# Will this change to a Trainium2 kernel pass its check?

The kernel runs 3 model parts in a row (nomic, lumina, bloom560) on the 8 cores of one Trainium2 chip. It is written with Tile and Bass and kept as a source tree under src/, which a build step joins into one file. The check builds it, runs it in the instruction-level simulator with the race detector on, and compares the outputs with a reference. The source before the change passes.

## The change

~~~diff
--- a/src/common/norm.py
+++ b/src/common/norm.py
@@ -1,4 +1,4 @@
-from src.common.names import ADD, EXP, LN, MUL, POW, SQUARE
+from src.common.names import ADD, EXP, IDENT, LN, MUL, POW, SQUARE
 class Norm:
     def __init__(self, k, x, c, sq, ln, r, nb, width, group, eps, banks):
         self.k, self.x, self.c, self.sq, self.ln, self.r = k, x, c, sq, ln, r
@@ -29,6 +29,19 @@
         self.deviations(ready)
         for b in range(0, self.nb, self.group):
             self.squares_of(b)
+    def apply(self, ready, gain, bias, out):
+        k, half, done = self.k, self.nb // 2, {}
+        k.act.wait(self.summed)
+        for b0 in (0, half):
+            c = self.c[:, b0 : b0 + half, :]
+            t = k.dve.do([ready], k.nc.vector.tensor_tensor, c, c, self.r.unsqueeze(1).to_broadcast([128, half, self.width]), MUL)
+            for b in range(b0, b0 + half):
+                scale, shift = gain[:, b : b + 1], bias[:, b : b + 1]
+                if b == b0:
+                    done[b] = k.act.do([t], k.nc.scalar.activation, out[:, b, :], self.c[:, b, :], IDENT, scale=scale, bias=shift)
+                else:
+                    done[b] = k.dve.do([t, self.summed], k.nc.vector.tensor_scalar, out[:, b, :], self.c[:, b, :], scale, shift, MUL, ADD)
+        return done
     def rstd_by_pool(self):
         k = self.k
         moved = k.free[self.banks[1]] = k.dve.do([self.squares], k.nc.vector.tensor_scalar, self.ln, self.var, 1.0 / (self.nb * 128), self.eps, MUL, ADD)
--- a/src/lumina/oproj.py
+++ b/src/lumina/oproj.py
@@ -36,8 +36,12 @@
             w.release(done)
         if o:
             norm.add(o - 1, xb[:, o - 1, :], cast)
-        ready = k.free[b] = dve.do([done], nc.vector.scalar_tensor_tensor, x[:, o, :], k.bank(b)[:, 0:OWN], gate[:, o : o + 1], xT[:, o % 6, :], MUL, ADD)
-        cast = act.do([ready], nc.scalar.copy, xb[:, o, :], x[:, o, :])
+        add = lambda out: dve.do([done], nc.vector.scalar_tensor_tensor, out, k.bank(b)[:, 0:OWN], gate[:, o : o + 1], xT[:, o % 6, :], MUL, ADD)
+        if o == KB - 1:
+            cast = add(xb[:, o, :])
+        ready = k.free[b] = add(x[:, o, :])
+        if o < KB - 1:
+            cast = act.do([ready], nc.scalar.copy, xb[:, o, :], x[:, o, :])
     norm.add(KB - 1, xb[:, KB - 1, :], cast)
     norm.center(ready)
     k.act.do([], nc.scalar.copy, k.at("b_x16")[:], x[:, 0:8, 0:16])
--- a/src/nomic/ffn.py
+++ b/src/nomic/ffn.py
@@ -1,5 +1,5 @@
 from src.common.linear import Weights, project
-from src.common.names import ADD, IDENT, MUL
+from src.common.names import ADD
 from src.common.norm import Norm
 from src.common.swiglu import SwiGLU
 from src.lumina import fold
@@ -11,6 +11,7 @@
     ffn = SwiGLU(k, "n", xb, k.t["n_xb"], Weights(k, "n_gate", 3, 2, 1024), Weights(k, "n_up", 3, 2, 1024), KB, FB, OWN, GROUP)
     for f in range(0, FB, GROUP):
         ffn.step(f)
+    nc.scalar.preload_act_table_set(k.EXP_LN)
     act.wait(pe.now)
     fold.take(k)
     w = Weights(k, "n_down", 3, 8, 256)
@@ -28,15 +29,14 @@
         if o:
             norm.add(o - 1, xb[:, o - 1, :], cast)
         fold.fold(k, o)
-        ready = k.free[b] = dve.do([done], nc.vector.scalar_tensor_tensor, x[:, o, :], k.bank(b)[:, 0:OWN], bias[:, o : o + 1], x[:, o, :], ADD, ADD)
-        cast = act.do([ready], nc.scalar.copy, xb[:, o, :], x[:, o, :])
+        add = lambda out: dve.do([done, k.t["n_res"]], nc.vector.scalar_tensor_tensor, out, k.bank(b)[:, 0:OWN], bias[:, o : o + 1], x[:, o, :], ADD, ADD)
+        if o == KB - 1:
+            cast = add(xb[:, o, :])
+        ready = k.free[b] = add(x[:, o, :])
+        if o < KB - 1:
+            cast = act.do([ready], nc.scalar.copy, xb[:, o, :], x[:, o, :])
     norm.add(KB - 1, xb[:, KB - 1, :], cast)
     norm.center(ready)
     fold.bias(k, 0)
-    dve.wait(norm.rstd())
-    y0T, gain, bias = k.at("n_y0T"), k.vec("nomic_g_m"), k.vec("nomic_b_m")
-    k.t["n_y0T"] = {}
-    for b in range(KB):
-        scaled = dve.tick(nc.vector.scalar_tensor_tensor(x[:, b, :], norm.c[:, b, :], gain[:, b : b + 1], norm.r, MUL, MUL))
-        k.t["n_y0T"][b] = act.do([scaled], nc.scalar.activation, y0T[:, b, :], x[:, b, :], IDENT, bias=bias[:, b : b + 1])
+    k.t["n_y0T"] = norm.apply(norm.rstd(), k.vec("nomic_g_m"), k.vec("nomic_b_m"), k.at("n_y0T"))
 
--- a/src/nomic/oproj.py
+++ b/src/nomic/oproj.py
@@ -1,5 +1,5 @@
 from src.common.linear import Weights, project
-from src.common.names import ADD, IDENT, MUL
+from src.common.names import ADD, MUL
 from src.common.norm import Norm
 from src.common.warm import warm
 from src.nomic.config import EPS, KB, OWN
@@ -19,16 +19,16 @@
             w.release(done)
         if o:
             norm.add(o - 1, xb[:, o - 1, :], cast)
+        if o == KB - 1:
+            cast = dve.do([done], nc.vector.tensor_tensor, xb[:, o, :], k.bank(b)[:, 0:OWN], ownT[:, o, :], ADD)
         ready = k.free[b] = dve.do([done], nc.vector.tensor_tensor, x[:, o, :], k.bank(b)[:, 0:OWN], ownT[:, o, :], ADD)
-        cast = act.do([ready], nc.scalar.copy, xb[:, o, :], x[:, o, :])
+        if o < KB - 1:
+            cast = act.do([ready], nc.scalar.copy, xb[:, o, :], x[:, o, :])
     norm.add(KB - 1, xb[:, KB - 1, :], cast)
     norm.center(ready)
     warm(k, 7, 4)
-    dve.wait(norm.rstd())
-    act.wait(norm.summed)
-    gain, bias = k.vec("nomic_g_a"), k.vec("nomic_b_a")
-    k.t["n_xb"] = {}
+    gain = k.vec("nomic_g_a")
+    k.t["n_xb"] = norm.apply(norm.rstd(), gain, k.vec("nomic_b_a"), xb)
     for b in range(KB):
-        scaled = dve.tick(nc.vector.scalar_tensor_tensor(x[:, b, :], norm.c[:, b, :], gain[:, b : b + 1], norm.r, MUL, MUL))
-        k.t["n_xb"][b] = act.do([scaled], nc.scalar.activation, xb[:, b, :], x[:, b, :], IDENT, bias=bias[:, b : b + 1])
+        k.t["n_res"] = k.pool.do([*k.t["n_xb"].values(), k.pool.now], nc.gpsimd.tensor_scalar, x[:, b, :], norm.c[:, b, :], gain[:, b : b + 1], None, MUL)
 
--- a/src/schedule.py
+++ b/src/schedule.py
@@ -35,18 +35,18 @@
         mod.product(k, 5)
     ex.send("mod", k.at("l_own")[:])
     with section(k, "nomic_tail"):
+        k.nc.scalar.preload_act_table_set(k.EXP_LN)
         heads.clear_max(k)
         l_inputs.tables(k)
         warm(k, 7, 2)
         oproj.run(k)
         ffn.run(k)
-        k.nc.scalar.preload_act_table_set(k.EXP_LN)
         z.run(k)
     ex.send("z", k.at("l_z")[:].rearrange("p b c -> p (b c)"))
     with section(k, "nomic_rows"):
         fold.split_bias(k)
         output.run(k)
-        warm(k, 5, 4)
+        warm(k, 5, 12)
     store_own_y0(k)
 def lumina(k, ex):
     with section(k, "lumina_qkv"):
~~~

## Review

The change adds Norm.apply in src/common/norm.py and moves the residual write of x to the pool engine in src/nomic/oproj.py. This read is to show how Norm sets summed, squares, rstd and its tiles c, r and ln before the change.

~~~text
$ cat -n src/common/norm.py | sed -n '1,80p'
1	from src.common.names import ADD, EXP, LN, MUL, POW, SQUARE
2	class Norm:
3	    def __init__(self, k, x, c, sq, ln, r, nb, width, group, eps, banks):
4	        self.k, self.x, self.c, self.sq, self.ln, self.r = k, x, c, sq, ln, r
5	        self.nb, self.width, self.group, self.eps = nb, width, group, eps
6	        self.banks = banks
7	        self.sum, self.var = (k.bank(b)[:, 0:width] for b in banks)
8	    def add(self, b, xb, ticket):
9	        k = self.k
10	        k.pe.wait(ticket, k.free[self.banks[0]] if b == 0 else None)
11	        inst = k.nc.tensor.matmul(self.sum, k.ones, xb, start=b == 0, stop=b == self.nb - 1)
12	        self.summed = k.pe.tick(inst)
13	    def deviations(self, ready):
14	        k, n, g = self.k, self.nb * 128, self.group
15	        k.dve.wait(ready, self.summed)
16	        self.centered, self.squared = {}, {}
17	        for b in range(0, self.nb, g):
18	            mean = self.sum.unsqueeze(1).to_broadcast([128, g, self.width])
19	            self.centered[b] = k.dve.tick(k.nc.vector.scalar_tensor_tensor(self.c[:, b : b + g, :], mean, -1.0 / n, self.x[:, b : b + g, :], MUL, ADD))
20	            self.squared[b] = k.act.do([self.centered[b]], k.nc.scalar.activation, self.sq[:, b : b + g, :], self.c[:, b : b + g, :], SQUARE)
21	        k.free[self.banks[0]] = self.centered[b]
22	    def squares_of(self, b):
23	        k = self.k
24	        k.pe.wait(self.squared[b], k.free[self.banks[1]] if b == 0 else None)
25	        for i in range(b, b + self.group):
26	            inst = k.nc.tensor.matmul(self.var, k.ones, self.sq[:, i, :], start=i == 0, stop=i == self.nb - 1)
27	        self.squares = k.pe.tick(inst)
28	    def center(self, ready):
29	        self.deviations(ready)
30	        for b in range(0, self.nb, self.group):
31	            self.squares_of(b)
32	    def rstd_by_pool(self):
33	        k = self.k
34	        moved = k.free[self.banks[1]] = k.dve.do([self.squares], k.nc.vector.tensor_scalar, self.ln, self.var, 1.0 / (self.nb * 128), self.eps, MUL, ADD)
35	        return k.pool.do([moved, k.pool.now], k.nc.gpsimd.tensor_tensor, self.r, self.ln, k.at("eps")[:, 2:3].to_broadcast([128, self.width]), POW)
36	    def rstd(self):
37	        k = self.k
38	        k.act.wait(self.squares)
39	        done = k.act.tick(k.nc.scalar.activation(self.ln, self.var, LN, scale=1.0 / (self.nb * 128), bias=k.eps[self.eps]))
40	        k.free[self.banks[1]] = done
41	        k.act.wait(done)
42	        return k.act.tick(k.nc.scalar.activation(self.r, self.ln, EXP, scale=-0.5))
~~~

norm.py shows deviations issuing a DVE write of c per group, SQUARE on the activation engine into sq, and rstd ending with an activation EXP into r. This read is to show which tiles src/nomic/oproj.py passes to Norm and which waits precede its residual and cast writes.

~~~text
$ cat -n src/nomic/oproj.py | sed -n '1,40p'
1	from src.common.linear import Weights, project
2	from src.common.names import ADD, IDENT, MUL
3	from src.common.norm import Norm
4	from src.common.warm import warm
5	from src.nomic.config import EPS, KB, OWN
6	def run(k):
7	    nc, pe, act, dve = k.nc, k.pe, k.act, k.dve
8	    recv, ownT, x, xb = k.at("n_recv"), k.at("n_ownT"), k.at("n_res"), k.at("n_xb")
9	    w = Weights(k, "n_o", 1, 8, 256)
10	    rhs = lambda i: recv[:, i // 2 :: 4, (i % 2) * 80 : (i % 2) * 80 + 80]
11	    norm = Norm(k, x, k.at("n_c"), k.at("n_sq"), k.at("n_ln")[:], k.at("n_r")[:], KB, OWN, 2, EPS, (2, 3))
12	    for o in range(KB):
13	        if o % 2 == 0:
14	            w.take()
15	        b = o % 2
16	        pe.wait(k.free[b])
17	        done = pe.tick(project(k, k.bank(b)[:, 0:OWN], w, o % 2 * 128, rhs, 8))
18	        if o % 2:
19	            w.release(done)
20	        if o:
21	            norm.add(o - 1, xb[:, o - 1, :], cast)
22	        ready = k.free[b] = dve.do([done], nc.vector.tensor_tensor, x[:, o, :], k.bank(b)[:, 0:OWN], ownT[:, o, :], ADD)
23	        cast = act.do([ready], nc.scalar.copy, xb[:, o, :], x[:, o, :])
24	    norm.add(KB - 1, xb[:, KB - 1, :], cast)
25	    norm.center(ready)
26	    warm(k, 7, 4)
27	    dve.wait(norm.rstd())
28	    act.wait(norm.summed)
29	    gain, bias = k.vec("nomic_g_a"), k.vec("nomic_b_a")
30	    k.t["n_xb"] = {}
31	    for b in range(KB):
32	        scaled = dve.tick(nc.vector.scalar_tensor_tensor(x[:, b, :], norm.c[:, b, :], gain[:, b : b + 1], norm.r, MUL, MUL))
33	        k.t["n_xb"][b] = act.do([scaled], nc.scalar.activation, xb[:, b, :], x[:, b, :], IDENT, bias=bias[:, b : b + 1])
~~~

norm.py's tiles are constructor arguments, so their placement is not shown there. This read is to show which tiles src/nomic/ffn.py passes to Norm, and how n_xb, x and n_y0T are read and written there.

~~~text
$ cat -n src/nomic/ffn.py | sed -n '1,60p'
1	from src.common.linear import Weights, project
2	from src.common.names import ADD, IDENT, MUL
3	from src.common.norm import Norm
4	from src.common.swiglu import SwiGLU
5	from src.lumina import fold
6	from src.nomic.config import EPS, FB, KB, OWN
7	GROUP = 3
8	def run(k):
9	    nc, pe, act, dve = k.nc, k.pe, k.act, k.dve
10	    x, xb = k.at("n_res"), k.at("n_xb")
11	    ffn = SwiGLU(k, "n", xb, k.t["n_xb"], Weights(k, "n_gate", 3, 2, 1024), Weights(k, "n_up", 3, 2, 1024), KB, FB, OWN, GROUP)
12	    for f in range(0, FB, GROUP):
13	        ffn.step(f)
14	    act.wait(pe.now)
15	    fold.take(k)
16	    w = Weights(k, "n_down", 3, 8, 256)
17	    bias = k.vec("nomic_b_a")
18	    norm = Norm(k, x, k.at("n_c"), k.at("n_sq"), k.at("n_ln")[:], k.at("n_r")[:], KB, OWN, 2, EPS, (2, 3))
19	    pe.wait(*ffn.done.values())
20	    for o in range(KB):
21	        if o % 2 == 0:
22	            w.take()
23	        b = o % 2
24	        pe.wait(k.free[b])
25	        done = pe.tick(project(k, k.bank(b)[:, 0:OWN], w, o % 2 * 128, lambda i: ffn.hid[:, i, :], FB))
26	        if o % 2:
27	            w.release(done)
28	        if o:
29	            norm.add(o - 1, xb[:, o - 1, :], cast)
30	        fold.fold(k, o)
31	        ready = k.free[b] = dve.do([done], nc.vector.scalar_tensor_tensor, x[:, o, :], k.bank(b)[:, 0:OWN], bias[:, o : o + 1], x[:, o, :], ADD, ADD)
32	        cast = act.do([ready], nc.scalar.copy, xb[:, o, :], x[:, o, :])
33	    norm.add(KB - 1, xb[:, KB - 1, :], cast)
34	    norm.center(ready)
35	    fold.bias(k, 0)
36	    dve.wait(norm.rstd())
37	    y0T, gain, bias = k.at("n_y0T"), k.vec("nomic_g_m"), k.vec("nomic_b_m")
38	    k.t["n_y0T"] = {}
39	    for b in range(KB):
40	        scaled = dve.tick(nc.vector.scalar_tensor_tensor(x[:, b, :], norm.c[:, b, :], gain[:, b : b + 1], norm.r, MUL, MUL))
41	        k.t["n_y0T"][b] = act.do([scaled], nc.scalar.activation, y0T[:, b, :], x[:, b, :], IDENT, bias=bias[:, b : b + 1])
~~~

nomic/oproj.py passes n_res, n_c, n_sq, n_ln and n_r with banks 2 and 3 to Norm, and n_xb block by block to norm.add. Hazards to decide: pool writes n_res while the FFN adds, apply rewrites n_c, DVE writes n_xb block KB-1, table sets. How does Core set its engines?

~~~text
$ cat -n src/common/core.py | sed -n '1,60p'
1	from src.common import consts
2	from src.common.arena import Arena
3	from src.common.lanes import Lane
4	from src.common.plan import KEPT, ONCE, SLOTS
5	from src.common.stream import Stream
6	class Core:
7	    EXP_LN, EXP_TANH = "natural_log_exp_and_others", "exp_and_others"
8	    def __init__(self, tc, ins, outs, base, plan):
9	        nc = tc.nc
10	        self.tc, self.nc, self.ins, self.outs = tc, nc, ins, outs
11	        self.marks, self.section = {}, None
12	        self.pe, self.act, self.dve, self.pool, self.sp = (
13	            Lane(tc, e, n) for e, n in ((nc.tensor, "pe"), (nc.scalar, "act"), (nc.vector, "dve"), (nc.gpsimd, "pool"), (nc.sync, "sp"))
14	        )
15	        self.arena = Arena(nc, base, plan)
16	        self.at, self.bank, self.free = self.arena.at, self.arena.bank, self.arena.bank_free
17	        self.stream = Stream(self, SLOTS, KEPT, ONCE)
18	        self.t = {}
19	    @property
20	    def ident(self):
21	        return self.at("ident")[:]
22	    @property
23	    def ones(self):
24	        return self.at("ones")[:]
25	    @property
26	    def eps(self):
27	        return {e: self.at("eps")[:, i : i + 1] for i, e in enumerate((1e-5, 1e-6))}
28	    def vec(self, name):
29	        return consts.vec(self, name)
~~~

The tiles n_res, n_xb, n_c, n_r and n_y0T are reached through k.at. This grep is to show every line in src that names them, with placement, readers and writers.

~~~text
$ grep -rnE 'n_res|n_xb|"n_c"|n_sq|"n_ln"|"n_r"|n_y0T' src
src/nomic/output.py:5:    y0T, y0 = k.at("n_y0T"), k.at("n_y0")
src/nomic/output.py:9:        pe.wait(k.t["n_y0T"][KB - 1], k.free[b])
src/nomic/plan.py:13:        attn["n_pT0"].at, ("n_res", (128, KB, OWN), F32), ("n_ln", (128, OWN), F32), ("n_r", (128, OWN), F32), ("n_y0T", (128, KB, OWN), BF),
src/nomic/plan.py:14:        ("n_c", (128, KB, OWN), F32), ("n_sq", (128, KB, OWN), BF), ("n_xb", (128, KB, OWN), BF),
src/nomic/ffn.py:10:    x, xb = k.at("n_res"), k.at("n_xb")
src/nomic/ffn.py:11:    ffn = SwiGLU(k, "n", xb, k.t["n_xb"], Weights(k, "n_gate", 3, 2, 1024), Weights(k, "n_up", 3, 2, 1024), KB, FB, OWN, GROUP)
src/nomic/ffn.py:18:    norm = Norm(k, x, k.at("n_c"), k.at("n_sq"), k.at("n_ln")[:], k.at("n_r")[:], KB, OWN, 2, EPS, (2, 3))
src/nomic/ffn.py:37:    y0T, gain, bias = k.at("n_y0T"), k.vec("nomic_g_m"), k.vec("nomic_b_m")
src/nomic/ffn.py:38:    k.t["n_y0T"] = {}
src/nomic/ffn.py:41:        k.t["n_y0T"][b] = act.do([scaled], nc.scalar.activation, y0T[:, b, :], x[:, b, :], IDENT, bias=bias[:, b : b + 1])
src/nomic/oproj.py:8:    recv, ownT, x, xb = k.at("n_recv"), k.at("n_ownT"), k.at("n_res"), k.at("n_xb")
src/nomic/oproj.py:11:    norm = Norm(k, x, k.at("n_c"), k.at("n_sq"), k.at("n_ln")[:], k.at("n_r")[:], KB, OWN, 2, EPS, (2, 3))
src/nomic/oproj.py:30:    k.t["n_xb"] = {}
src/nomic/oproj.py:33:        k.t["n_xb"][b] = act.do([scaled], nc.scalar.activation, xb[:, b, :], x[:, b, :], IDENT, bias=bias[:, b : b + 1])
src/lumina/z.py:8:    y0T, xT = view(k.at("n_y0T")[:])[:, :, :, 0:64], k.at("l_xT")
src/lumina/z.py:11:        norm.add(b, y0T[:, b], k.t["n_y0T"][b])
src/lumina/z.py:13:            done = dve.do([k.t["n_y0T"][b]], nc.vector.tensor_copy, view(xT[:, b - 2 : b + 1, :]), y0T[:, b - 2 : b + 1])
~~~

The grep shows z.py line 13 copying three y0T blocks after one ticket, and output.py line 9 waiting only on block KB-1, while apply splits blocks over two engines. This read is to show every wait of z.run around these copies.

~~~text
$ cat -n src/lumina/z.py | sed -n '1,50p'
1	from src.common.names import MUL
2	from src.common.norm import Norm
3	from src.lumina import fold
4	from src.lumina.config import EPS, OWN
5	def run(k):
6	    nc, dve = k.nc, k.dve
7	    view = lambda ap: ap.rearrange("p b (h j) -> p b h j", h=2)
8	    y0T, xT = view(k.at("n_y0T")[:])[:, :, :, 0:64], k.at("l_xT")
9	    norm = Norm(k, xT, k.at("l_c6"), k.at("l_sq6"), k.at("l_ln")[:], k.at("l_r")[:], 6, OWN, 3, EPS, (0, 1))
10	    for b in range(6):
11	        norm.add(b, y0T[:, b], k.t["n_y0T"][b])
12	        if b % 3 == 2:
13	            done = dve.do([k.t["n_y0T"][b]], nc.vector.tensor_copy, view(xT[:, b - 2 : b + 1, :]), y0T[:, b - 2 : b + 1])
14	    norm.center(done)
15	    fold.bias(k, 1)
16	    dve.wait(norm.rstd())
17	    for b in (0, 3):
18	        dve.tick(nc.vector.tensor_tensor(k.at("l_z")[:, b : b + 3, :], norm.c[:, b : b + 3, :], norm.r.unsqueeze(1).to_broadcast([128, 3, OWN]), MUL))
~~~

z.py line 13 indexes blocks b-2 to b, so the value of KB and the half decide which blocks were written by the activation engine. This grep is to show KB and OWN.

~~~text
$ grep -rnE 'KB|OWN' src/nomic/config.py
8:KB = D // 128
13:OWN = 160
~~~

core.py builds each engine as a Lane from src/common/lanes.py, which has not been shown. This grep is to show the whole of Lane: wait, tick, do and now.

~~~text
$ grep -rnE . src/common/lanes.py
1:class Lane:
2:    def __init__(self, tc, engine, name):
3:        self.engine, self.name = engine, name
4:        self.sem, self.count, self.seen = tc.alloc_semaphore(name), 0, {}
5:    def tick(self, inst):
6:        inst.then_inc(self.sem, 1)
7:        self.count += 1
8:        return self, self.count
9:    def wait(self, *tickets):
10:        for ticket in tickets:
11:            source, count = ticket or (self, 0)
12:            if self.seen.get(source.name, 0) < count:
13:                self.engine.wait_ge(source.sem, count)
14:                self.seen[source.name] = count
15:    def do(self, tickets, call, *args, **kw):
16:        self.wait(*tickets)
17:        return self.tick(call(*args, **kw))
18:    @property
19:    def now(self):
20:        return self, self.count
21:class Load:
22:    def __init__(self, tc, name):
23:        self.sem, self.name, self.count = tc.alloc_semaphore(name), name, 0
24:    def tick(self, inst):
25:        inst.then_inc(self.sem, 16)
26:        self.count += 16
27:        return self, self.count
~~~

Lane.wait adds semaphore waits only for the given tickets, so within a section the ordering of DVE and ACT rests on them. For the copy of blocks 0 to 2, z.py line 13 waits only on block 2's ticket, which apply makes a DVE ticket, while block 0 is written by the activation engine: a likely race. Of the n_y0T tickets, output.py line 9 waits on that of block KB-1 alone. This read is to show whether output.run has other waits on the y0T blocks.

~~~text
$ cat -n src/nomic/output.py | sed -n '1,40p'
1	from src.common.names import BF
2	from src.nomic.config import KB
3	def run(k):
4	    nc, pe = k.nc, k.pe
5	    y0T, y0 = k.at("n_y0T"), k.at("n_y0")
6	    for h in range(2):
7	        b = 4 + h
8	        ps = k.bank(b, BF)[0:80, 0 : KB * 128].rearrange("p (b c) -> p b c", b=KB)
9	        pe.wait(k.t["n_y0T"][KB - 1], k.free[b])
10	        for i in range(KB):
11	            inst = nc.tensor.transpose(ps[:, i, :], y0T[:, i, 80 * h : 80 * h + 80], k.ident)
12	        done = pe.tick(inst)
13	        lane, copy = (k.act, nc.scalar.copy) if h else (k.dve, nc.vector.tensor_copy)
14	        lane.wait(done)
15	        k.free[b] = lane.tick(copy(y0[:, h, :], ps.rearrange("p b c -> p (b c)")))
~~~

output.py adds no wait for n_y0T blocks other than block KB-1, though its PE comes after z's adds. This grep is to show how SwiGLU waits on the n_xb tickets.

~~~text
$ grep -rnE . src/common/swiglu.py
1:from src.common.linear import project
2:from src.common.names import ADD, MUL, TANH
3:class SwiGLU:
4:    def __init__(self, k, prefix, x, ready, gate, up, nk, nf, width, group):
5:        self.k, self.x, self.ready, self.gate, self.up = k, x, ready, gate, up
6:        self.nk, self.nf, self.width, self.group = nk, nf, width, group
7:        self.hid = k.at(f"{prefix}_hid")
8:        self.tanh, self.silu = ([k.at(f"{prefix}_{n}{i}") for i in range(2)] for n in ("tanh", "silu"))
9:        self.done, self.tanh_free, self.silu_free = {}, {}, {}
10:    def step(self, f):
11:        k, nc, i = self.k, self.k.nc, f // self.group % 2
12:        g, w = min(self.group, self.nf - f), self.width
13:        ps = [k.bank(b + i)[:, 0 : g * w].rearrange("p (n c) -> p n c", n=g) for b in (4, 6)]
14:        done = []
15:        for j, (weights, bank) in enumerate(((self.gate, 4 + i), (self.up, 6 + i))):
16:            k.pe.wait(k.free[bank])
17:            for n in range(g):
18:                c = (f + n) * 128
19:                if c % weights.cc == 0:
20:                    weights.take()
21:                if f == 0 and n == 0 and j == 0:
22:                    for b in range(self.nk):
23:                        k.pe.wait(self.ready[b])
24:                        inst = nc.tensor.matmul(ps[j][:, n, :], weights.at(b, 0), self.x[:, b, :], start=b == 0, stop=b == self.nk - 1)
25:                else:
26:                    inst = project(k, ps[j][:, n, :], weights, c % weights.cc, lambda b: self.x[:, b, :], self.nk)
27:                if (c + 128) % weights.cc == 0:
28:                    weights.release(k.pe.tick(inst))
29:                    inst = None
30:            done.append(k.pe.tick(inst) if inst is not None else k.pe.now)
31:        tanh, silu = self.tanh[i][:, 0:g, :], self.silu[i][:, 0:g, :]
32:        k.act.wait(done[0], self.tanh_free.get(i))
33:        t = k.act.tick(nc.scalar.activation(tanh, ps[0], TANH, scale=0.5))
34:        k.dve.wait(t)
35:        s = k.dve.tick(nc.vector.scalar_tensor_tensor(silu, tanh, 1.0, ps[0], ADD, MUL))
36:        self.tanh_free[i] = k.free[4 + i] = s
37:        k.dve.wait(s, done[1])
38:        self.done[f] = k.free[6 + i] = k.dve.tick(nc.vector.scalar_tensor_tensor(self.hid[:, f : f + g, :], silu, 0.5, ps[1], MUL, MUL))
~~~

SwiGLU line 23 waits on each n_xb ticket, closing its PE reads. z.py line 13 remains the decisive line, where DVE reads y0T blocks 0 and 3 without waiting for their writes on the activation engine.

## Verdict

1. apply with KB = 6 gives half = 3: ACT writes n_y0T blocks 0 and 3, DVE writes 1, 2, 4 and 5. Before, ACT wrote all six in order, so a later ACT ticket covered earlier blocks.
2. z.py line 13 copies blocks b-2 to b on DVE after ticket b alone. Tickets 2 and 5 are now DVE's own. Lane.wait (lanes.py lines 9 to 14) waits only for the tickets given. DVE's last ACT ticket is rstd's, ahead of both IDENT writes; the DVE path from apply to line 13 adds none. Blocks 0 and 3 are read unordered with their ACT writes.
3. output.py line 9 waits on block 5 only, but z.py line 11 made PE wait for each block earlier: closed.
4. n_xb: swiglu.py line 23 waits per block; apply's writes follow summed. Closed.
5. n_res and n_c: pool waits for all n_xb tickets, and the FFN add waits for the last pool ticket before DVE rewrites either. Closed.
6. The in-place n_c multiply waits for rstd, which follows SQUARE on ACT. Closed.
7. Block 5 of n_xb in the FFN: the DVE write follows done, which follows the gate and up matmuls on PE. Closed.
8. Table-set insertion after the moved preloads was not opened; still open, weighed as small.
9. Step 2 weighs most: likely a data race on n_y0T.

Forecast: data race.

## The check

~~~text
tile_stack_nomic_lumina_bloom560.py: 45 modules, 1743 lines
E   concourse.bass_interp.WorkerRaceCondition: Worker process crashed during simulation: 1 (exit code 1), 2 (exit code 1), 3 (exit code 1), 4 (exit code 1), 5 (exit code 1), 6 (exit code 1), 7 (exit code 1), 8 (exit code 1)
E   Worker 1 raised bass_rust.RaceCondition: Single-core race (core 0)
E   READ(timed_kernel/n_y0T_2421) without proper synchronization with prior op WRITE(timed_kernel/n_y0T_2421) which is Activation instruction #147, but this READ is only synchronized with Activation instructions through #146.
E   Prior Instruction I-2425 : ACT Activation wait:S[dve]>=216 out=[dt.bfloat16@timed_kernel/n_y0T_2421_set:[[960, 128], [1, 160]]] in=[dt.float32@timed_kernel/n_c_1582_set:[[960, 128], [1, 160]], dt.float32@timed_kernel/table_672_set+30:[[128, 128], [1, 1]], dt.float32@timed_kernel/table_672_set+24:[[128, 128], [1, 1]], 0] func=ActivationFunctionType.Identity  update:S[act]++1 layer=timed_kernel
E   Current Instruction I-2446 : DVE TensorCopy out=[dt.bfloat16@timed_kernel/l_xT_2435_set:[[768, 128], [1, 384]]] in=[dt.bfloat16@timed_kernel/n_y0T_2421_set:[[960, 128], [80, 6], [1, 64]]]  update:S[dve]++1 layer=timed_kernel
E   Prior WRITE AP: PhysicalAccessPattern(ap=[[960, 128], [1, 160]], offset=0, dtype=dt.bfloat16, dynamic_ap_info=None, memref='timed_kernel/n_y0T_2421', memsetref='timed_kernel/n_y0T_2421_set', shape_register=None, bass_ap=None)
E   Current READ AP: PhysicalAccessPattern(ap=[[960, 128], [80, 6], [1, 64]], offset=0, dtype=dt.bfloat16, dynamic_ap_info=None, memref='timed_kernel/n_y0T_2421', memsetref='timed_kernel/n_y0T_2421_set', shape_register=None, bass_ap=None)
E   Shadow view of prior WRITE:1505
E   Shadow view of current READ:1528
E   Prior Instruction Traceback:
E     File "test_sim_stack_nomic_lumina_bloom560.py", line 1161, in test_tile_stack_nomic_lumina_bloom560
E       _rtest()
E     File "test_sim_stack_nomic_lumina_bloom560.py", line 867, in test_tile_stack_nomic_lumina_bloom560
E       _ret = tile_stack_nomic_lumina_bloom560_kernel(tc, ins, outs)
E     File "src/main.py:8, in tile_stack_nomic_lumina_bloom560_kernel
E       schedule__run(tc, ins, outs)
E     File "src/schedule.py:176, in schedule__run
E       schedule__nomic(k, ex)
E     File "src/schedule.py:43, in schedule__nomic
E       nomic_ffn__run(k)
E     File "src/nomic/ffn.py:41, in nomic_ffn__run
E       k.t["n_y0T"] = norm.apply(norm.rstd(), k.vec("nomic_g_m"), k.vec("nomic_b_m"), k.at("n_y0T"))
E     File "src/common/norm.py:41, in apply
E       done[b] = k.act.do([t], k.nc.scalar.activation, out[:, b, :], self.c[:, b, :], common_names__IDENT, scale=scale, bias=shift)
E     File "src/common/lanes.py:17, in do
E       return self.tick(call(*args, **kw))
E   Current Instruction Traceback:
E     File "test_sim_stack_nomic_lumina_bloom560.py", line 1161, in test_tile_stack_nomic_lumina_bloom560
E       _rtest()
E     File "test_sim_stack_nomic_lumina_bloom560.py", line 867, in test_tile_stack_nomic_lumina_bloom560
E       _ret = tile_stack_nomic_lumina_bloom560_kernel(tc, ins, outs)
E     File "src/main.py:8, in tile_stack_nomic_lumina_bloom560_kernel
E       schedule__run(tc, ins, outs)
E     File "src/schedule.py:176, in schedule__run
E       schedule__nomic(k, ex)
E     File "src/schedule.py:44, in schedule__nomic
E       lumina_z__run(k)
E     File "src/lumina/z.py:13, in lumina_z__run
E       done = dve.do([k.t["n_y0T"][b]], nc.vector.tensor_copy, view(xT[:, b - 2 : b + 1, :]), y0T[:, b - 2 : b + 1])
E     File "src/common/lanes.py:17, in do
E       return self.tick(call(*args, **kw))
E   caused by RuntimeError: in instruction I-2446: OpDebugInfo(OpDebugInfoData { op_name: None, tensorizer_id: None, filename: Some("tile_stack_nomic_lumina_bloom560.py"), lineno: Some(61), bass_funcname: Some("common_lanes__Lane.do"), kernel_name: Some("test_tile_stack_nomic_lumina_bloom560:timed_kernel"), 
E   (The other workers' errors are in this exception's `raised`, and on stderr.)
1 failed
~~~

## Finding the cause

The output shows DVE copy I-2446, from z.py line 13, reading n_y0T synchronized with activation instructions only through 146, while 147 writes block 0. This grep is to show where l_xb of the changed lumina/oproj.py lies and who touches it.

~~~text
$ grep -rnE 'l_xb|l_mT|"l_res"|l_xT|n_y0T' src
src/nomic/output.py:5:    y0T, y0 = k.at("n_y0T"), k.at("n_y0")
src/nomic/output.py:9:        pe.wait(k.t["n_y0T"][KB - 1], k.free[b])
src/nomic/plan.py:13:        attn["n_pT0"].at, ("n_res", (128, KB, OWN), F32), ("n_ln", (128, OWN), F32), ("n_r", (128, OWN), F32), ("n_y0T", (128, KB, OWN), BF),
src/nomic/ffn.py:41:    k.t["n_y0T"] = norm.apply(norm.rstd(), k.vec("nomic_g_m"), k.vec("nomic_b_m"), k.at("n_y0T"))
src/lumina/plan.py:8:        ("l_shift", (128, 12), BF), ("l_xT", (128, 6, OWN), BF), ("l_ln", (128, OWN), F32), ("l_r", (128, OWN), F32),
src/lumina/plan.py:23:        heads, ("l_res", (128, KB, OWN), F32), *((f"l_h{q}", (128, KB, n), BF) for q, (_, n) in enumerate(PARTS)), ("l_c", (128, KB, OWN), F32),
src/lumina/plan.py:26:    over = {**pack(tail["l_tanh0"].at, ("l_mT", (128, KB, OWN), BF), ("l_sq", (128, KB, OWN), BF)), **pack(tail["l_h0"].at, ("l_xb", (128, KB, OWN), BF))}
src/lumina/plan.py:27:    assert tail["l_hid1"].end <= attn["b_keys"].at and tail["l_res"].end <= at
src/lumina/ffn.py:98:    k.t[f"l_y{q % 2}"] = dve.do([read, k.t.get(f"l_yT{q % 2}")], nc.vector.tensor_tensor, yT, y, k.at("l_res")[:, blocks, t0 : t0 + n], ADD)
src/lumina/oproj.py:10:    k.t["l_mT"] = {}
src/lumina/oproj.py:20:        k.free[g] = k.t["l_mT"][g] = lane.tick(copy(k.at("l_mT")[:, 4 * g : 4 * g + 4, :].rearrange("p b c -> p (b c)"), ps))
src/lumina/oproj.py:25:    x, xT, xb, mT = k.at("l_res"), k.at("l_xT"), k.at("l_xb"), k.at("l_mT")
src/lumina/oproj.py:28:    pe.wait(*k.t["l_mT"].values())
src/lumina/z.py:8:    y0T, xT = view(k.at("n_y0T")[:])[:, :, :, 0:64], k.at("l_xT")
src/lumina/z.py:11:        norm.add(b, y0T[:, b], k.t["n_y0T"][b])
src/lumina/z.py:13:            done = dve.do([k.t["n_y0T"][b]], nc.vector.tensor_copy, view(xT[:, b - 2 : b + 1, :]), y0T[:, b - 2 : b + 1])
~~~

The race output leaves the later sections unrun. This read is to show the changed src/lumina/oproj.py as it now stands around the direct write of xb's last block and the readers after it.

~~~text
$ cat -n src/lumina/oproj.py | sed -n '21,60p'
21	def run(k):
22	    nc, pe, act, dve = k.nc, k.pe, k.act, k.dve
23	    keys(k, range(8), 2)
24	    transpose_mix(k)
25	    x, xT, xb, mT = k.at("l_res"), k.at("l_xT"), k.at("l_xb"), k.at("l_mT")
26	    w, gate = Weights(k, "l_o", 3, 4, 512), mod(k, 2)
27	    norm = Norm(k, x, k.at("l_c"), k.at("l_sq"), k.at("l_ln")[:], k.at("l_r")[:], KB, OWN, 3, EPS, (6, 7))
28	    pe.wait(*k.t["l_mT"].values())
29	    for o in range(KB):
30	        if o % 4 == 0:
31	            w.take()
32	        b = o % 2
33	        pe.wait(k.free[b])
34	        done = pe.tick(project(k, k.bank(b)[:, 0:OWN], w, o % 4 * 128, lambda i: mT[:, i, :], KB))
35	        if o % 4 == 3:
36	            w.release(done)
37	        if o:
38	            norm.add(o - 1, xb[:, o - 1, :], cast)
39	        add = lambda out: dve.do([done], nc.vector.scalar_tensor_tensor, out, k.bank(b)[:, 0:OWN], gate[:, o : o + 1], xT[:, o % 6, :], MUL, ADD)
40	        if o == KB - 1:
41	            cast = add(xb[:, o, :])
42	        ready = k.free[b] = add(x[:, o, :])
43	        if o < KB - 1:
44	            cast = act.do([ready], nc.scalar.copy, xb[:, o, :], x[:, o, :])
45	    norm.add(KB - 1, xb[:, KB - 1, :], cast)
46	    norm.center(ready)
47	    k.act.do([], nc.scalar.copy, k.at("b_x16")[:], x[:, 0:8, 0:16])
48	    k.t["l_r"] = norm.rstd()
49	def part(k, q):
50	    nc, dve, (t0, n) = k.nc, k.dve, PARTS[q]
51	    cols, spread = slice(t0, t0 + n), lambda ap: ap.unsqueeze(2).to_broadcast([128, KB, n])
52	    c = k.at("l_c")[:, :, cols]
53	    done = dve.do([k.t["l_r"]], nc.vector.tensor_tensor, c, c, k.at("l_r")[:, cols].unsqueeze(1).to_broadcast([128, KB, n]), MUL)
54	    done = dve.do([done], nc.vector.tensor_tensor, c, c, spread(k.at("l_scale")[:, 1, :]), MUL)
55	    dve.do([done], nc.vector.tensor_tensor, k.at(f"l_h{q}")[:], c, spread(mod(k, 3)), ADD)
~~~

The traceback places the write at norm.py line 41 and the read at z.py line 13. This grep is to show the lines of the check's output that carry a worker's raised error, the missing synchronization and the two instructions, to see whether more than one pair is printed.

~~~text
$ grep -rnE 'raised bass_rust|without proper synchronization|Current Instruction I-|Prior Instruction I-' check.log
558:E   Worker 1 raised bass_rust.RaceCondition: Single-core race (core 0)
559:E   READ(timed_kernel/n_y0T_2421) without proper synchronization with prior op WRITE(timed_kernel/n_y0T_2421) which is Activation instruction #147, but this READ is only synchronized with Activation instructions through #146.
561:E   Prior Instruction I-2425 : ACT Activation wait:S[dve]>=216 out=[dt.bfloat16@timed_kernel/n_y0T_2421_set:[[960, 128], [1, 160]]] in=[dt.float32@timed_kernel/n_c_1582_set:[[960, 128], [1, 160]], dt.float32@timed_kernel/table_672_set+30:[[128, 128], [1, 1]], dt.float32@timed_kernel/table_672_set+24:[[128, 128], [1
562:E   Current Instruction I-2446 : DVE TensorCopy out=[dt.bfloat16@timed_kernel/l_xT_2435_set:[[768, 128], [1, 384]]] in=[dt.bfloat16@timed_kernel/n_y0T_2421_set:[[960, 128], [80, 6], [1, 64]]]  update:S[dve]++1 layer=timed_kernel
~~~

check.log shows one pair, printed for worker 1 (core 0) alone, I-2425 on ACT against I-2446 on DVE; l_xb lies over the l_h tiles, and its PE readers precede the summed wait, so no second cause was seen. Does a wait on the tickets of all three blocks each copy reads cure z.py line 13?

The message names a DVE TensorCopy (I-2446, z.py line 13) that reads n_y0T and is synchronized with activation instructions only through 146, while instruction 147 (I-2425, norm.py line 41 inside apply) writes n_y0T block 0. Before the change ACT wrote each block in order, so waiting for the ticket of block b covered blocks b-2 and b-1. apply, called at ffn.py line 41, gives blocks 0 and 3 to ACT and the other four to DVE. The tickets of blocks 2 and 5, on which the copies wait, are now DVE tickets, and between the wait for rstd in apply and these copies nothing on DVE waits for ACT. The copy of blocks 0 to 2 can therefore run ahead of the write of block 0; blocks 3 to 5 have the same gap.

~~~diff
--- a/src/lumina/z.py
+++ b/src/lumina/z.py
@@ -10,7 +10,7 @@
     for b in range(6):
         norm.add(b, y0T[:, b], k.t["n_y0T"][b])
         if b % 3 == 2:
-            done = dve.do([k.t["n_y0T"][b]], nc.vector.tensor_copy, view(xT[:, b - 2 : b + 1, :]), y0T[:, b - 2 : b + 1])
+            done = dve.do([k.t["n_y0T"][i] for i in range(b - 2, b + 1)], nc.vector.tensor_copy, view(xT[:, b - 2 : b + 1, :]), y0T[:, b - 2 : b + 1])
     norm.center(done)
     fold.bias(k, 1)
     dve.wait(norm.rstd())
~~~

The check likely passes. Each copy in z.py then waits for the ACT ticket of block 0 or 3 as well as for the DVE tickets. PE in output.py already follows the z adds, which wait for each block. The later sections did not run and could still hold a fault.

~~~text
tile_stack_nomic_lumina_bloom560.py: 45 modules, 1743 lines
Relative error of output 0 in the simulator: 3.199e-03
Relative error of output 1 in the simulator: 3.838e-03
Relative error of output 2 in the simulator: 6.000e-03
1 passed
~~~

## Why

Norm.apply in src/common/norm.py has ACT write blocks 0 and 3 of n_y0T and DVE the other four; before, src/nomic/ffn.py had ACT write all six in block order. The DVE copy at src/lumina/z.py line 13 reads three blocks but waited only for the last one's ticket, now DVE's own. The race detector reported that copy, I-2446, as synchronized with ACT through instruction 146, while 147 writes block 0. With only that line changed, to wait for all three tickets, the check passed. The runs do not separately show a race on block 3.

In these runs, z.py's wait for the last block's ticket held while one engine wrote all the copied blocks in order, failed once two engines shared them, and a wait for each block's ticket held with the shared writes.

Read before the verdict: src/common/norm.py:1-80, src/nomic/oproj.py:1-40, src/nomic/ffn.py:1-60, src/common/core.py:1-60, src/lumina/z.py:1-50, src/nomic/output.py:1-40.
